# Will this change to a Trainium2 kernel pass its check?

The kernel runs 3 model parts in a row (bertl, mixerl, mpt1b) on the 8 cores of one Trainium2 chip. It is written with Tile and Bass and kept as a source tree under src/, which a build step joins into one file. The check builds it, runs it in the instruction-level simulator with the race detector on, and compares the outputs with a reference. The source before the change passes.

## The change

~~~diff
--- a/src/schedule.py
+++ b/src/schedule.py
@@ -91,7 +91,7 @@
             k.stream.drip(1)
         part(0, 1)
         outproj.project_b(k)
-        k.stream.drip(1)
+        k.stream.drip(2)
         part(1)
         units(2, (0, 1))
         outproj.flip_b(k)
@@ -133,14 +133,14 @@
         behind = link.group(4)
         down(k, "wd", "hidB0", 1, "part7")
         channelnorm.norm(k)
-        k.stream.drip(3)
+        k.stream.drip(2)
         down(k, "wd", "hidB1", 0, "part8")
         channelnorm.flip(k)
         for c in range(4):
             link.gather(a[f"alln{c}"][:], a[f"n1T{c}"][:], "R p k t -> S p R k t")
         channelnorm.keep(k)
         down(k, "wd", "hidB1", 1, "part9")
-        warm(k, 6, 0)
+        warm(k, 3, 0)
         early = link.group(3)
         folds = iter(range(16))
         def unit(name, n_folds, drips=0):
@@ -171,7 +171,7 @@
         unit((3, 0), 0)
         finish.add_first(k)
         finish.finish_first(k, lambda *sums: norm.norm(k, *sums))
-        k.stream.drip(5)
+        k.stream.drip(3)
         for m in range(1, 4):
             unit((3, m), 0)
         norm.flip(k)
@@ -182,7 +182,7 @@
         for j in (4, 5):
             unit(j, 0)
             send_part(k, link, f"mrp{j}", f"mpart{j}", last)
-        k.stream.drip(7)
+        k.stream.drip(9)
         mpt1b_finish.odd_rows(k)
         secondnorm.add_up(k, "B", [6, 7, 8, 9])
         secondnorm.second_norm(k, "B")
~~~

## Review

The diff moves drip counts of k.stream and shortens one warm call in src/schedule.py. The first question is what stands in the first part of the schedule.

~~~text
$ cat -n src/schedule.py | sed -n '1,80p'
1	from concourse.mybir import EngineType
2	from src.bertl import config as bertl
3	from src.bertl import loads as bertl_loads
4	from src.bertl import outproj, residual, secondnorm
5	from src.bertl import plan as bertl_plan
6	from src.bertl.attention import group_a, group_b
7	from src.common import consts, gain, layout, mlp, plan, rows, stream
8	from src.common.arena import Arena, plan_of
9	from src.common.ctx import Ctx
10	from src.common.exchange import Link
11	from src.common import output
12	from src.common.section import Sems
13	from src.common.warm import warm
14	from src.mixerl import channelnorm, finish, tokenmix, tokennorm
15	from src.mixerl import config as mixerl
16	from src.mixerl import loads as mixerl_loads
17	from src.mixerl import plan as mixerl_plan
18	from src.mpt1b import config as mpt1b
19	from src.mpt1b import finish as mpt1b_finish
20	from src.mpt1b import fold, norm
21	from src.mpt1b import loads as mpt1b_loads
22	from src.mpt1b import plan as mpt1b_plan
23	def run(tc, ins, outs):
24	    k = Ctx(tc, ins, outs)
25	    k.a = Arena(tc.nc, plan_of([plan.PLAN, bertl_plan.PLAN, mixerl_plan.PLAN, mpt1b_plan.PLAN]))
26	    k.sems, k.stream = Sems(tc), stream.Stream(k)
27	    k.every = output.buffers(k)
28	    with tc.manual_schedule():
29	        tc.nc.scalar.preload_act_table_set("natural_log_exp_and_others")
30	        bertl_loads.head(k)
31	        rows.table(k, 4)
32	        consts.matrices(k)
33	        bertl_loads.value_bias(k)
34	        consts.other_heads(k)
35	        mixerl_loads.rows(k)
36	        bertl_loads.rest(k)
37	        bertl_loads.vectors(k, "vecs1", mixerl.VECS)
38	        mixerl_loads.weights(k)
39	        rows.broadcast(k, *("r_" + n for n, _ in (*bertl_loads.ROWS, *mixerl_loads.ROWS)))
40	        bertl_loads.own_rows(k)
41	        mixerl_loads.later(k)
42	        for part in ((0, 1), (0, 0), (1, 0), (1, 1)):
43	            mpt1b_loads.up(k, *part)
44	        mpt1b_loads.down(k)
45	        first_link(k)
46	        second_link(k)
47	        third_link(k)
48	        fourth_link(k)
49	def up(k, w, x, hid, m, layer, drips=0):
50	    cols, col = ("cols0", bertl.COL["b_up"]) if layer == "bertl" else ("cols1", mixerl.COL["b_c0up"])
51	    mlp.up(k, k.a[w], k.a[x], k.a[hid], m, k.a[cols], col)
52	    k.stream.drip(drips)
53	def down(k, w, hid, j, part, drips=0):
54	    mlp.down(k, k.a[w], k.a[hid], j, k.a[part])
55	    k.stream.drip(drips)
56	def send_part(k, link, dst, src, group=None):
57	    link.scatter(k.a[dst][:], k.a[src][:], "R (S q) n -> S (R q) n", group=group, S=8)
58	def rows_out(k, link, i, first, last, src):
59	    output.gather_rows(link, k.every[i][128 * first : 128 * last, :], src)
60	def store_tiles(k, i, first, last):
61	    out, src = (t[128 * first : 128 * last, :].rearrange("(a e) c -> e a c", e=16) for t in (k.outs[i], k.every[i]))
62	    output.store(k, out, src)
63	def first_link(k):
64	    a = k.a
65	    with Link(k, "attention", 5, [a[n][:] for n in ("recvA", "recvB", *(f"allxA{c}" for c in range(3)))]) as link:
66	        group_a(k)
67	        link.scatter(a["recvA"][:], a["mixA"][:], "R p S t -> S p R t")
68	        residual.start_a(k)
69	        k.stream.drip(10)
70	        group_b(k)
71	        for c in range(3):
72	            link.gather(a[f"allxA{c}"][:], a[f"x1TA{c}"][:], "R p k t -> S p R k t")
73	        link.scatter(a["recvB"][:], a["mixB"][:], "R p S t -> S p R t")
74	        k.nc.scalar.preload_act_table_set("gelu_apprx_tanh_and_others")
75	        residual.biases(k)
76	        residual.keep(k, "A")
77	def second_link(k):
78	    a = k.a
79	    outs = [a[n][:] for n in ("allxA3", "allxB0", "allxB1", *(f"rp{j}" for j in range(6)), "ht", "ot")]
80	    with Link(k, "tokens", 10, [*outs, k.every[0][0:768, :]]) as link:
~~~

Those lines showed the start up to second_link, with k.stream built at line 26 and drip(10) at line 69; the changed drips lie further down. The next question is what stands around the changed drips and the warm call in the next links.

~~~text
$ cat -n src/schedule.py | sed -n '80,159p'
80	    with Link(k, "tokens", 10, [*outs, k.every[0][0:768, :]]) as link:
81	        def units(c, ms, drips=0):
82	            for m in ms:
83	                up(k, "wu", f"allxA{c}", f"hidA{c}", m, "bertl", drips)
84	        early = link.group(4)
85	        def part(j, drips=0):
86	            c, at = layout.chunk(j, bertl.CHUNKS)
87	            down(k, "wd", f"hidA{c}", at, f"part{j}", drips)
88	            send_part(k, link, f"rp{j}", f"part{j}", early if j < 4 else None)
89	        for c in range(2):
90	            mlp.ups(k, a["wu"], a[f"allxA{c}"], a[f"hidA{c}"], a["cols0"], bertl.COL["b_up"], c)
91	            k.stream.drip(1)
92	        part(0, 1)
93	        outproj.project_b(k)
94	        k.stream.drip(1)
95	        part(1)
96	        units(2, (0, 1))
97	        outproj.flip_b(k)
98	        for name in ("A3", "B0", "B1"):
99	            link.gather(a["allx" + name][:], a["x1T" + name][:], "R p k t -> S p R k t")
100	        consts.columns(k, "vecs1", "cols1", 6)
101	        consts.selectors(k)
102	        residual.keep(k, "B")
103	        units(2, (2, 3))
104	        for j in range(2, 5):
105	            part(j)
106	        units(3, range(4))
107	        secondnorm.add_kept(k)
108	        part(5)
109	        k.pid = k.nc.sync.partition_id()
110	        k.pid_both = k.nc.partition_id([EngineType.SP, EngineType.Activation])
111	        secondnorm.add_up(k, "A", [0, 1, 2, 3])
112	        secondnorm.add_up(k, "A", [4])
113	        gain.start_fold(k, "cwu", "cols1", mixerl.COL["b_c0"], mixerl.COL["b_c0up"], 0)
114	        secondnorm.add_up(k, "A", [5])
115	        k.stream.drip(7)
116	        secondnorm.second_norm(k, "A")
117	        tokennorm.norm(k)
118	        link.scatter(a["ht"][:], a["h"][:], "R (j q) (S c) -> S (R q) j c", hold=True, S=8, q=16)
119	        gain.finish_fold(k, "cwu", "cols1", mixerl.COL["g_c0"])
120	        for j in (0, 3):
121	            rows_out(k, link, 0, j, j + 3, a["y0A"][16 * j : 16 * j + 48])
122	        for i in range(2):
123	            for m in range(4):
124	                up(k, "wu", f"allxB{i}", f"hidB{i}", m, "bertl")
125	        down(k, "wd", "hidB0", 0, "part6")
126	        tokenmix.sums(k)
127	        tokenmix.mix(k)
128	        link.scatter(a["ot"][:], a["o2"][:], "R (S q) j c -> S (j q) (R c)", hold=True, S=8, q=16)
129	def third_link(k):
130	    a = k.a
131	    outs = (*(f"alln{c}" for c in range(4)), *(f"mrp{j}" for j in range(6)), *(f"rp{j}" for j in range(6, 10)), "palln0", "palln1")
132	    with Link(k, "channels", 11, [*(a[n][:] for n in outs), k.every[1][0:512, :]]) as link:
133	        behind = link.group(4)
134	        down(k, "wd", "hidB0", 1, "part7")
135	        channelnorm.norm(k)
136	        k.stream.drip(3)
137	        down(k, "wd", "hidB1", 0, "part8")
138	        channelnorm.flip(k)
139	        for c in range(4):
140	            link.gather(a[f"alln{c}"][:], a[f"n1T{c}"][:], "R p k t -> S p R k t")
141	        channelnorm.keep(k)
142	        down(k, "wd", "hidB1", 1, "part9")
143	        warm(k, 6, 0)
144	        early = link.group(3)
145	        folds = iter(range(16))
146	        def unit(name, n_folds, drips=0):
147	            if isinstance(name, tuple):
148	                up(k, "cwu", f"alln{name[0]}", f"mhid{name[0]}", name[1], "mixerl", drips)
149	            else:
150	                c, at = layout.chunk(name)
151	                down(k, "cwd", f"mhid{c}", at, f"mpart{name}", drips)
152	                if name < 4:
153	                    send_part(k, link, f"mrp{name}", f"mpart{name}", early if name < 3 else None)
154	            for _ in range(n_folds):
155	                fold.fold(k, next(folds))
156	        for m in range(4):
157	            unit((0, m), 1)
158	        unit((1, 0), 1)
159	        unit(0, 1)
~~~

The import at line 7 of src/schedule.py names stream in src.common. The question is what one drip issues, on which queue, and what happens to pieces left over or asked for too often.

~~~text
$ cat -n src/common/stream.py | sed -n '1,80p'
1	RING = 8
2	class Stream:
3	    def __init__(self, k):
4	        self.k, self.n, self.waiting = k, 0, []
5	        self.ring, self.turn_of_ring = [k.tc.alloc_semaphore(f"load_{i}") for i in range(RING)], 0
6	        self.softs = 0
7	        self.gate_sem, self.gates = k.tc.alloc_semaphore("gate"), 0
8	    def _next(self, n=1):
9	        at = self.turn_of_ring
10	        self.turn_of_ring += n
11	        return [(at + i) % RING for i in range(n)]
12	    def _soft(self):
13	        self.softs += 1
14	        return self.k.tc.alloc_semaphore(f"load_soft{self.softs}")
15	    def _section(self, done):
16	        self.n += 1
17	        return self.k.tc.tile_critical(name=f"load{self.n}", done=done)
18	    def load(self, tensor, parts, queue=None):
19	        sem = self._soft() if queue is self.k.nc.gpsimd else self.ring[self._next()[0]]
20	        with self._section({(sem, 16 * len(parts)): [tensor[:]]}):
21	            for out, src in parts:
22	                (queue or self.k.nc.sync).dma_start(out=out, in_=src).then_inc(sem, 16)
23	    def indirect(self, tensors, start):
24	        sem = self._soft()
25	        with self._section({(sem, 16): [t[:] for t in tensors]}):
26	            start().then_inc(sem, 16)
27	    def rows(self, pairs):
28	        sem = self.ring[self._next()[0]]
29	        with self._section({(sem, 16 * len(pairs)): [t[:] for t, _ in pairs]}):
30	            for tensor, src in pairs:
31	                self.k.nc.sync.dma_start(out=tensor[0:1, :], in_=src[:].unsqueeze(0)).then_inc(sem, 16)
32	    def _pieces(self, tensor, src):
33	        kt, m = tensor.shape[1], tensor.shape[2]
34	        rows = src[:, :].rearrange("(k p) m -> p k m", p=128)
35	        step = max(1, 1024 // m)
36	        return [(tensor, tensor[:, i : i + step, :], rows[:, i : i + step, :]) for i in range(0, kt, step)]
37	    def _load(self, pieces, gate=False):
38	        k, sems, counts, done = self.k, self.ring, [0] * RING, {}
39	        with self._section(done):
40	            if gate:
41	                self._gate()
42	            for r, (tensor, out, src) in zip(self._next(len(pieces)), pieces):
43	                if counts[r]:
44	                    k.nc.sync.wait_ge(sems[r], counts[r])
45	                k.nc.sync.dma_start(out=out, in_=src).then_inc(sems[r], 16)
46	                counts[r] += 16
47	                done.setdefault((sems[r], counts[r]), []).append(tensor[:])
48	    def weight(self, tensor, src, when=None):
49	        (when or self.now)(self._pieces(tensor, src))
50	    def _gate(self):
51	        self.gates += 1
52	        self.k.nc.tensor.nop().then_inc(self.gate_sem, 1)
53	        self.k.nc.sync.wait_ge(self.gate_sem, self.gates)
54	    def turn(self):
55	        with self._section({}):
56	            self._gate()
57	    def now(self, pieces):
58	        self._load(list(pieces))
59	    def later(self, pieces):
60	        self.waiting += pieces
61	    def drip(self, n=1):
62	        if n and self.waiting:
63	            self._load(self.waiting[:n], True)
64	            del self.waiting[:n]
~~~

stream.py lines 37 to 64 show drip issuing the next waiting pieces on nc.sync behind a gate on nc.tensor, with a wait on repeated counters; line 1 sets RING = 8. The counts in the drip calls sum to 36 pieces on both sides (10+1+1+1+1+7+3+5+7 before, 10+1+1+1+2+7+2+3+9 after). Which tensors are queued through later, and in what order?

~~~text
$ grep -rnE '\.later|\.weight\(|\.drip|waiting|stream\.(load|rows|indirect|now|turn)|\bwarm\(' src
src/mpt1b/loads.py:8:    k.stream.later(_up(k, h, i))
src/mpt1b/loads.py:11:        k.stream.later(_block(k, f"pwd{i}", k.ins["mpt1b_w_down"], 0, 512 * i))
src/bertl/loads.py:9:    k.stream.load(k.a[vecs], loads, queue)
src/bertl/loads.py:11:    a, ins, load = k.a, k.ins, k.stream.load
src/bertl/loads.py:23:    k.stream.load(k.a["bv"], [(k.a["bv"][0:1, :], k.ins["bertl_b_v"][:].unsqueeze(0))], k.nc.gpsimd)
src/bertl/loads.py:29:    stream.rows([(a["r_" + n], ins["bertl_" + src]) for n, src in ROWS])
src/bertl/loads.py:31:        stream.weight(a[n], ins["bertl_" + src])
src/schedule.py:41:        mixerl_loads.later(k)
src/schedule.py:52:    k.stream.drip(drips)
src/schedule.py:55:    k.stream.drip(drips)
src/schedule.py:69:        k.stream.drip(10)
src/schedule.py:91:            k.stream.drip(1)
src/schedule.py:94:        k.stream.drip(1)
src/schedule.py:115:        k.stream.drip(7)
src/schedule.py:136:        k.stream.drip(3)
src/schedule.py:143:        warm(k, 6, 0)
src/schedule.py:164:                k.stream.turn()
src/schedule.py:174:        k.stream.drip(5)
src/schedule.py:185:        k.stream.drip(7)
src/schedule.py:191:    assert not k.stream.waiting
src/common/warm.py:8:def warm(k, n, pair):
src/common/stream.py:4:        self.k, self.n, self.waiting = k, 0, []
src/common/stream.py:60:        self.waiting += pieces
src/common/stream.py:62:        if n and self.waiting:
src/common/stream.py:63:            self._load(self.waiting[:n], True)
src/common/stream.py:64:            del self.waiting[:n]
src/common/rows.py:27:        k.stream.indirect([tensor, index], lambda: nc.gpsimd.indirect_dma_start(
src/mixerl/loads.py:3:    k.stream.rows([(k.a["r_" + n], k.ins["mixerl_" + src]) for n, src in ROWS])
src/mixerl/loads.py:6:        k.stream.weight(k.a[n], k.ins["mixerl_" + src])
src/mixerl/loads.py:8:    k.stream.weight(k.a["cwd"], k.ins["mixerl_w_c0down"], k.stream.later)
~~~

The grep showed that src/mixerl/loads.py line 8 and src/mpt1b/loads.py lines 8 and 11 feed the waiting list. What pieces do the mpt1b loads add, and in which order?

~~~text
$ cat -n src/mpt1b/loads.py | sed -n '1,30p'
1	def _block(k, name, src, row, col):
2	    for i, w in enumerate(k.a.pieces(name, 4)):
3	        r = row + 256 * i
4	        yield w, w[:], src[r : r + 256, col : col + 512].rearrange("(k p) m -> p k m", p=128)
5	def _up(k, h, i):
6	    return _block(k, f"pwu{h}{i}", k.ins["mpt1b_w_up"], 1024 * i, 512 * h)
7	def up(k, h, i):
8	    k.stream.later(_up(k, h, i))
9	def down(k):
10	    for i in (1, 2, 0, 3):
11	        k.stream.later(_block(k, f"pwd{i}", k.ins["mpt1b_w_down"], 0, 512 * i))
~~~

The waiting list receives cwd from mixerl first and then the mpt1b weights. At which offsets, shapes and phases does the mpt1b plan place the pwu and pwd tiles?

~~~text
$ cat -n src/mpt1b/plan.py | sed -n '1,70p'
1	from src.common.ctx import BF, F32
2	from src.mpt1b.config import PARTS, PIECES
3	PLAN = {
4	    "odd": (6144, (128, 2, 128), BF, 4, 5),
5	    "fold0": (137728, (128, 512), F32, 4, 4),
6	    "fold1": (139776, (128, 512), F32, 4, 4),
7	    "phid": (96768, (128, 8, 2, 128), BF, 5, 5),
8	    "pn": (36864, (96, 1024), BF, 4, 5),
9	}
10	for _n, _at, _first in (("00", 145920, 1), ("01", 179200, 1), ("10", 154112, 2), ("11", 162304, 2)):
11	    for _i in range(4):
12	        PLAN[f"pwu{_n}.{_i}"] = (_at + 2048 * _i, (128, 2, 512), BF, _first, 5)
13	for _i, (_at, _first) in enumerate(((187904, 4), (198144, 3), (51200, 4), (59392, 4))):
14	    for _j in range(4):
15	        PLAN[f"pwd{_i}.{_j}"] = (_at + 2048 * _j, (128, 2, 512), BF, _first, 5)
16	for _i in range(2):
17	    PLAN[f"palln{_i}"] = (127488 + 2048 * _i, (128, 8, 4, 32), BF, 4, 5)
18	    PLAN[f"pnT{_i}"] = (80128 + 256 * _i, (128, 4, 32), BF, 4, 5)
19	for _i, (_, _, _c0, _w) in enumerate(PIECES):
20	    _at = 1024 * (_i - (_c0 > 0)) + 2 * _c0
21	    PLAN[f"prp{_i}"] = (100864 + _at, (128, _w), BF, 5, 5)
22	    PLAN[f"ppart{_i}"] = (109056 + _at, (128, _w), BF, 5, 5)
23	_at = 10240
24	for _j, (_n, _pieces, _) in enumerate(PARTS):
25	    _w = sum(PIECES[_i][3] for _i in _pieces)
26	    PLAN["all_y2" + _n] = (_at, (128, _w), BF, 5, 5)
27	    PLAN["y2" + _n] = (67584 + 256 * _j, (128, 128), BF, 5, 5)
28	    _at += 2 * _w
~~~

The waiting list starts with cwd, whose length depends on its shape. What offset, shape and phase has cwd, and which other mixerl tiles lie near the streamed weights?

~~~text
$ cat -n src/mixerl/plan.py | sed -n '1,75p'
1	from src.common.ctx import BF, F32
2	from src.common.layout import CHUNKS
3	PLAN = {
4	    "wtu": (6144, (128, 6, 512), BF, 0, 3),
5	    "wtd": (12288, (128, 4, 768), BF, 0, 3),
6	    "cwu": (18432, (128, 8, 512), BF, 0, 4),
7	    "cwd": (26624, (128, 4, 1024), BF, 0, 4),
8	    "r_gt": (79872, (128, 128), BF, 0, 4),
9	    "r_bt": (81920, (128, 128), BF, 0, 4),
10	    "wsum": (608, (128, 4), F32, 2, 3),
11	    "r_bcd": (83968, (96, 1024), BF, 0, 4),
12	    "ht": (4544, (128, 6, 128), BF, 1, 3),
13	    "ot": (194048, (96, 1024), BF, 1, 3),
14	    "x1m": (174592, (96, 1024), F32, 3, 4),
15	    "h": (187904, (96, 1024), BF, 3, 3),
16	    "h1": (189952, (128, 4, 128), BF, 3, 3),
17	    "o2": (190976, (128, 6, 128), BF, 3, 3),
18	    "n1": (196096, (96, 1024), BF, 3, 3),
19	    "y1": (196096, (96, 1024), BF, 4, 5),
20	    "kept": (34816, (64, 1024), BF, 4, 4),
21	}
22	for _i, (_a, _b) in enumerate(CHUNKS):
23	    PLAN[f"n1T{_i}"] = (206848 + 256 * _a, (128, 8, 16 * (_b - _a)), BF, 3, 4)
24	    PLAN[f"alln{_i}"] = (88576 + 2048 * _a, (128, 8, 8, 16 * (_b - _a)), BF, 3, 4)
25	    PLAN[f"mhid{_i}"] = (109056 + 1024 * _a, (128, 4, _b - _a, 128), BF, 4, 4)
26	for _j, _at in enumerate((67584, 69632, 71680, 77824, 133632, 135680)):
27	    PLAN[f"mpart{_j}"] = (115200 + 2048 * _j, (128, 1024), BF, 4, 4)
28	    PLAN[f"mrp{_j}"] = (_at, (128, 1024), BF, 4, 4)
~~~

Streamed weights may take bytes that bertl tiles leave. What offset, shape and phase do the bertl tiles have?

~~~text
$ cat -n src/bertl/plan.py | sed -n '1,80p'
1	from src.bertl.config import CHUNKS
2	from src.common.ctx import BF, F32
3	PLAN = {
4	    "part": (4384, (128, 10, 2, 2), F32, 0, 1),
5	    "bv": (4544, (128, 128), BF, 0, 0),
6	    "neg": (4800, (128, 10, 2), F32, 0, 0),
7	    "wo": (34816, (128, 8, 1024), BF, 0, 2),
8	    "wu": (51200, (128, 8, 512), BF, 0, 3),
9	    "wd": (59392, (128, 4, 1024), BF, 0, 3),
10	    "recvA": (86016, (128, 8, 80), BF, 0, 1),
11	    "recvB": (87296, (128, 8, 80), BF, 0, 2),
12	    "y0B": (86016, (64, 1024), BF, 4, 5),
13	    "xT0": (129536, (128, 8, 640), BF, 0, 0),
14	    "xT1": (139776, (128, 8, 640), BF, 0, 0),
15	    "s": (133632, (128, 1024), F32, 1, 3),
16	    "t": (137728, (128, 1024), F32, 1, 3),
17	    "s2": (141824, (128, 1024), F32, 1, 4),
18	    "t2": (170496, (128, 1024), F32, 2, 4),
19	    "wq": (150016, (128, 8, 128), BF, 0, 0),
20	    "wk": (152064, (128, 8, 128), BF, 0, 0),
21	    "wv": (154112, (128, 8, 128), BF, 0, 0),
22	    "q0": (156160, (128, 1280), BF, 0, 1),
23	    "q1": (158720, (128, 1280), BF, 0, 1),
24	    "k0": (161280, (128, 1280), BF, 0, 1),
25	    "k1": (163840, (128, 1280), BF, 0, 1),
26	    "v": (168960, (128, 10, 256), BF, 0, 1),
27	    "nm": (174080, (128, 10, 128), BF, 0, 1),
28	    "mixA": (176640, (128, 8, 80), BF, 0, 1),
29	    "mixB": (177920, (128, 8, 80), BF, 0, 1),
30	    "xbB": (187904, (80, 1024), F32, 0, 2),
31	    "xoA": (202240, (80, 1024), BF, 0, 1),
32	    "xoB": (204288, (80, 1024), BF, 0, 1),
33	    "nrmB": (192000, (80, 1024), BF, 1, 2),
34	    "nrmA": (196096, (80, 1024), BF, 1, 2),
35	    "r_bab": (198144, (96, 1024), F32, 0, 2),
36	    "y0A": (209408, (96, 1024), BF, 2, 4),
37	}
38	for _i, _n in enumerate(("bo", "ga", "ba", "gm", "bm", "bd")):
39	    PLAN["r_" + _n] = (67584 + 2048 * _i, (96, 1024), BF, 0, 4 if _n in ("gm", "bm") else 2)
40	for _i, (_a, _b) in enumerate(CHUNKS):
41	    PLAN[f"x1TA{_i}"] = (206336 + 256 * _a, (128, 8, 16 * (_b - _a)), BF, 1, 1) if _a < 5 else (178176, (128, 8, 16), BF, 2, 2)
42	    PLAN[f"allxA{_i}"] = (88576 + 2048 * _a, (128, 8, 8, 16 * (_b - _a)), BF, 0, 2)
43	    PLAN[f"hidA{_i}"] = (203264 + 1024 * _a, (128, 4, _b - _a, 128), BF, 2, 2)
44	for _i in range(2):
45	    PLAN[f"x1TB{_i}"] = (202240 + 512 * _i, (128, 8, 32), BF, 2, 2)
46	    PLAN[f"allxB{_i}"] = (100864 + 4096 * _i, (128, 8, 8, 32), BF, 0, 3)
47	    PLAN[f"hidB{_i}"] = (38912 + 2048 * _i, (128, 4, 2, 128), BF, 3, 3)
48	for _i in range(4):
49	    PLAN[f"p{_i}"] = (109056 + 2048 * _i, (128, 2, 512), BF, 1, 1)
50	for _i, _n in enumerate(("ls", "rec")):
51	    PLAN[_n] = (117248 + 2048 * _i, (128, 512), F32, 1, 1)
52	    PLAN[_n + "1"] = (166400 + 1024 * _i, (128, 256), F32, 1, 1)
53	for _j in range(10):
54	    PLAN[f"x{_j}"] = (109056 + 2048 * _j, (128, 1024), BF, 0, 0)
55	for _j in range(6):
56	    PLAN[f"part{_j}"] = (109056 + 2048 * _j, (128, 1024), BF, 2, 3)
57	    PLAN[f"rp{_j}"] = (121344 + 2048 * _j, (128, 1024), BF, 1, 3)
58	for _j in range(4):
59	    PLAN[f"part{6 + _j}"] = (43008 + 2048 * _j, (128, 1024), BF, 3, 4)
60	    PLAN[f"rp{6 + _j}"] = (100864 + 2048 * _j, (128, 1024), BF, 4, 4)
~~~

Schedule lines 41 to 44 and the loads order the waiting list as cwd 0 to 3, pwu01, pwu00, pwu10 12 to 15, pwu11, pwd1 20 to 23, pwd2, pwd0, pwd3 32 to 35. Hazards opened: pwu10.2 over q0 and q1 earlier, pwd1.1 over r_bab earlier, pwd2.3 and pwd0.0 later, nine pieces on eight ring counters. The plan puts pwd1.1 at 200192 to 202240, the second half of r_bab (198144, 4096 bytes per row). Which lines read or write r_bab?

~~~text
$ grep -rnE 'r_bab|alloc_sbuf|pwd|pwu|"q0"|"q1"|\[f"q|alloc_semaphore' src
src/mpt1b/plan.py:12:        PLAN[f"pwu{_n}.{_i}"] = (_at + 2048 * _i, (128, 2, 512), BF, _first, 5)
src/mpt1b/plan.py:15:        PLAN[f"pwd{_i}.{_j}"] = (_at + 2048 * _j, (128, 2, 512), BF, _first, 5)
src/mpt1b/fold.py:7:    (w, w2), tmp, f2 = (a[f"pwu{h}{j}.{f // 2}"] for j in range(2)), a[f"fold{i % 2}"], f % 2
src/mpt1b/loads.py:6:    return _block(k, f"pwu{h}{i}", k.ins["mpt1b_w_up"], 1024 * i, 512 * h)
src/mpt1b/loads.py:11:        k.stream.later(_block(k, f"pwd{i}", k.ins["mpt1b_w_down"], 0, 512 * i))
src/bertl/probs.py:24:            mm = nc.tensor.matmul(a.pairs[i][:, h, cols], lhsT=a[f"k{h}"][:, 128 * key : 128 * key + 128], rhs=a[f"q{h}"][:, queries], start=True, stop=True)
src/bertl/plan.py:22:    "q0": (156160, (128, 1280), BF, 0, 1),
src/bertl/plan.py:23:    "q1": (158720, (128, 1280), BF, 0, 1),
src/bertl/plan.py:35:    "r_bab": (198144, (96, 1024), F32, 0, 2),
src/bertl/attention.py:79:            s.ends(m, a[f"q{h}"], a[f"k{h}"], a["ident"])
src/bertl/scores.py:15:                lhsT = a[f"q{h}"][:, (5 * b + i0 + t) * 128 : (5 * b + i0 + t + 1) * 128]
src/bertl/scores.py:43:    first = s.act.mark(nc.scalar.copy(out=a["q0"][64:66, cols], in_=a.bank(i)[64:66, : n * 128]))
src/bertl/scores.py:44:    k.free[i] = s.act.mark(nc.scalar.copy(out=a["q1"][0:2, cols], in_=a.bank(i)[0:2, : n * 128]))
src/bertl/residual.py:20:        add(k, "r_bab", "r_ba", "r_bd")
src/bertl/residual.py:32:            m = s.dve.mark(v.tensor_tensor(out=kept(k, g), in0=x, in1=a["r_bab"][:rows], op=ALU.add))
src/bertl/residual.py:34:            s.dve.wait(norms.affine(k, s.dve, x, t, x, mean, r, a["r_ga"][:rows], a["r_bab"][:rows]))
src/bertl/residual.py:36:        s.ends(m, a[sn], a[tn], a["nrmA"] if g == "A" else a[f"ln{i}"], a["r_ga"], a["r_bab"])
src/schedule.py:197:        started = [mlp.begin(k, a.pieces("pwu00", 4), halves, m) for m in range(2)]
src/schedule.py:199:            mlp.up(k, a.pieces(f"pwu{m // 4}0", 4), halves, a["phid"], m, None, 0, wm=m % 4, begun=started[m] if m < 2 else None, q=mpt1b.Q)
src/schedule.py:207:            mlp.down(k, a.pieces(f"pwd{n}", 4), a["phid"], g, a[f"ppart{i}"], c0)
src/schedule.py:221:        output.settle(k, [f"ppart{j}" for j in range(3, 9)] + [f"prp{j}" for j in range(9)] + ["y2" + p for p in parts[-3:]] + ["all_y2" + p for p in parts[:-1]] + [f"pwd{j}.{m}" for j in (0, 2, 3) for m in range(4)], ["sel", "power"])
src/common/section.py:21:        self.sets = [{n: tc.alloc_semaphore(f"{n}_{i}") for n in names} for i in range(3)]
src/common/arena.py:34:            self.placed[name] = self.nc.alloc_sbuf_tensor_at(name, list(shape), dt, offset=BASE + off)
src/common/stream.py:5:        self.ring, self.turn_of_ring = [k.tc.alloc_semaphore(f"load_{i}") for i in range(RING)], 0
src/common/stream.py:7:        self.gate_sem, self.gates = k.tc.alloc_semaphore("gate"), 0
src/common/stream.py:14:        return self.k.tc.alloc_semaphore(f"load_soft{self.softs}")
src/common/consts.py:20:        for name, rows, value in (("q0", slice(64, 128), 0.0), ("q1", slice(0, 64), 0.0), ("k0", slice(64, 128), 1.0), ("k1", slice(0, 64), 1.0), ("nm", slice(0, 128), 0.0)):
~~~

The src grep showed r_bab written in src/bertl/residual.py at line 20, read at lines 32 and 34 and ended at line 36, and pwd1 first read by mlp.down at schedule line 207. Which function holds these lines and is any of them run after the drip(7) at schedule line 115?

~~~text
$ cat -n src/bertl/residual.py | sed -n '1,60p'
1	from src.bertl.config import GROUPS, ROWS
2	from src.common import norms
3	from src.common.ctx import ALU, BF
4	from src.common.section import Section
5	def add(k, out, x, y):
6	    a, s = k.a, k.s
7	    m = s.dve.mark(k.nc.vector.tensor_tensor(out=a[out][:], in0=a[x][:], in1=a[y][: a[x].shape[0]], op=ALU.add))
8	    s.ends(m, a[out], a[x], a[y])
9	def start_a(k):
10	    nc, a = k.nc, k.a
11	    rows, (_, _, _, pair) = GROUPS["A"][1], ROWS["A"]
12	    with Section(k, "start_a") as s:
13	        for n in range(2):
14	            mm = nc.tensor.matmul(a.pairs[pair][:rows, n, :], lhsT=a["ident"][:rows, :rows], rhs=a["xoA"][:, n * 512 : (n + 1) * 512], start=True, stop=False)
15	        m = s.pe.mark(mm)
16	        nc.tensor.keepalive_nop([nc.tensor.lower_ap(a["wo"][:])])
17	        s.ends(m, a["xoA"], a["ident"], a.pairs[pair], a["wo"])
18	def biases(k):
19	    with Section(k, "biases"):
20	        add(k, "r_bab", "r_ba", "r_bd")
21	def kept(k, g):
22	    return k.a[ROWS[g][1]][: GROUPS[g][1]].bitcast(BF)[:, :1024]
23	def keep(k, g):
24	    a, v = k.a, k.nc.vector
25	    rows = GROUPS[g][1]
26	    sn, tn, i, _ = ROWS[g]
27	    mean, r = a[f"ln{i}"][:rows, 12:13], a[f"ln{i}"][:rows, 16:17]
28	    x, t = a[sn][:rows], a[tn][:rows]
29	    with Section(k, "keep" + g) as s:
30	        if g == "A":
31	            s.dve.wait(s.dve.mark(v.tensor_tensor(out=x, in0=a["nrmA"][:], in1=a["r_ga"][:rows], op=ALU.mult)))
32	            m = s.dve.mark(v.tensor_tensor(out=kept(k, g), in0=x, in1=a["r_bab"][:rows], op=ALU.add))
33	        else:
34	            s.dve.wait(norms.affine(k, s.dve, x, t, x, mean, r, a["r_ga"][:rows], a["r_bab"][:rows]))
35	            m = s.dve.mark(v.tensor_copy(out=kept(k, g), in_=x))
36	        s.ends(m, a[sn], a[tn], a["nrmA"] if g == "A" else a[f"ln{i}"], a["r_ga"], a["r_bab"])
~~~

r_bab ends in residual.keep. Piece 14, pwu10.2, now lands on q0 and q1 earlier; which marks end both at attention.py line 79?

~~~text
$ cat -n src/bertl/attention.py | sed -n '25,104p'
25	        for w in ("wq", "wk"):
26	            run(inproj.project(k, w, 0, c0, 320, dve=(1,)))
27	        if c0 == 0:
28	            run(inproj.values(k, 0, t0, n))
29	            run(flips((3, 4), True))
30	    other = scores.both(k, 0, ((0, 4), (4, 1)))
31	    main, last = flips((5, 6, 7, 8, 9), False), inproj.values(k, 0, t0, n, dve=True)
32	    for _ in range(5):
33	        run(main, 2)
34	        run(other, 1)
35	    run(other, 1)
36	    run(last, 1)
37	    scores.rows(k)
38	    run(other, 1)
39	    run(last, 1)
40	    run(other)
41	    run(last)
42	def block1(k):
43	    s = k.s
44	    k.max_pairs, k.turn_banks = (0, 2), (2, 3)
45	    read, other = gain.through(k, "wu", "cols0", COL["b_up"], 3), scores.maxima(k, 1, 0, 3)
46	    run(other, 1)
47	    run(inproj.project(k, "wq", 1, 320, 320, bank=7))
48	    gain.scale(k, s.act, "wu", "cols0", COL["g_a"], read)
49	    v = inproj.values(k, 1, 0, 4)
50	    run(v, 2)
51	    run(other, 1)
52	    run(v, 1)
53	    run(other, 1)
54	    run(v)
55	    run(other)
56	    run(inproj.values(k, 1, 4, 1))
57	    s.ends(s.pe.last(), *(k.a[n] for n in ("wq", "wk", "wv", "xT0", "xT1", "v", "bv", "ones")))
58	def group_a(k):
59	    a = k.a
60	    with Section(k, "attention") as s:
61	        block0(k)
62	        late = chain(*(inproj.project(k, w, 1, c0, 320, dve=(0, 1), bank=bank) for w, c0, bank in (("wk", 0, 7), ("wk", 320, 6), ("wq", 0, 7))))
63	        for i in probs.pipeline(k, (0, 1), late):
64	            scores.rows(k, bank=6) if i == 1 else None
65	        residual.add(k, "xoA", "xoA", "r_bo")
66	        probs.divide(k, 0, 1)
67	        s.makes(k.mixed, a["mixA"])
68	        p = [f"p{i}" for i in range(4)]
69	        s.ends(k.sums[1], *(a[n] for n in (*(f"x{j}" for j in range(10)), *p, "vecs0", "cols0", "bias")))
70	        s.ends(s.act.last(), *(a[n] for n in (*p, "ls", "rec", "ls1", "rec1")))
71	        block1(k)
72	        leave(k)
73	        s.ends(s.dve.last(), *(a[n] for n in ("rec", "rec1", "bias")))
74	        s.ends(s.act.last(), a["v"])
75	def leave(k):
76	    a, s = k.a, k.s
77	    for h in range(2):
78	        for m in (*k.qk_ready[1, h], *(k.row_ready[t][h] for t in k.row_ready), k.scored):
79	            s.ends(m, a[f"q{h}"], a[f"k{h}"], a["ident"])
80	    for bank in range(8):
81	        for mark in k.free[bank] if isinstance(k.free[bank], list) else [k.free[bank]]:
82	            if mark:
83	                s.ends(mark, a.pairs[bank // 2])
84	def group_b(k):
85	    a = k.a
86	    with Section(k, "group_b") as s:
87	        other = scores.maxima(k, 1, 3, 2)
88	        def between(n, r):
89	            if (n, r) in ((0, 0), (0, 1), (0, 5)):
90	                run(other, 1)
91	            if (n, r) == (1, 0):
92	                run(other)
93	            if (n, r) in ((0, 2), (1, 2)):
94	                scores.rows(k)
95	        made = outproj.project(k, "A", between)
96	        outproj.norm(k, "A", made)
97	        for i in probs.pipeline(k, (2, 3)):
98	            if i == FLIP_AT:
99	                outproj.flip(k, "A")
100	                residual.add(k, "xbB", "xoB", "r_bo")
101	        p = [a[f"p{i}"] for i in range(4)]
102	        s.ends(k.sums[3], *p, a["v"])
103	        s.ends(s.act.last(), *p)
104	        probs.divide(k, 2, 3)
~~~

leave at attention.py lines 75 to 79 ends q0 and q1. Does group_b end q0 and q1 too?

~~~text
$ cat -n src/bertl/attention.py | sed -n '84,135p'
84	def group_b(k):
85	    a = k.a
86	    with Section(k, "group_b") as s:
87	        other = scores.maxima(k, 1, 3, 2)
88	        def between(n, r):
89	            if (n, r) in ((0, 0), (0, 1), (0, 5)):
90	                run(other, 1)
91	            if (n, r) == (1, 0):
92	                run(other)
93	            if (n, r) in ((0, 2), (1, 2)):
94	                scores.rows(k)
95	        made = outproj.project(k, "A", between)
96	        outproj.norm(k, "A", made)
97	        for i in probs.pipeline(k, (2, 3)):
98	            if i == FLIP_AT:
99	                outproj.flip(k, "A")
100	                residual.add(k, "xbB", "xoB", "r_bo")
101	        p = [a[f"p{i}"] for i in range(4)]
102	        s.ends(k.sums[3], *p, a["v"])
103	        s.ends(s.act.last(), *p)
104	        probs.divide(k, 2, 3)
105	        s.makes(k.mixed, a["mixB"])
106	        leave(k)
107	        for line in (s.act, s.dve):
108	            s.ends(line.last(), *(a[n] for n in ("ls", "rec", "ls1", "rec1")))
~~~

Those lines show that leave ends both q tiles in group_b (attention.py 106). Order, counts and the list length are settled by lines read. What does the check say of the changed kernel?

## Verdict

1. The change moves pieces between drips and shortens warm. Drips sum to 36 on both sides (10+1+1+1+1+7+3+5+7 and 10+1+1+1+2+7+2+3+9), equal to cwd 4 + pwu 16 + pwd 16, so the assert at schedule.py 191 holds.
2. Earlier pieces: 14 (pwu10.2, 158208 to 160256) lies on q0 and q1. Their last users are in group_b, whose leave ends both (attention.py 75-79, 106).
3. Piece 21 (pwd1.1, 200192 to 202240) lies on r_bab, last read in residual.keep B, schedule line 102, ended at residual.py 36, ahead of line 115.
4. Later pieces: 27 (pwd2.3) and 28 (pwd0.0) come at line 185, still before mlp.down at 207. Of the old users, wu and h ended in second_link.
5. Nine pieces on eight counters: piece 35 waits for piece 27's 16 (stream.py 43-44), and done lists 16 and 32. drip(10) takes the same path. Each gate waits for a PE nop traced before it.
6. The aliased write of piece 14 or 21 weighs most; it stays ordered. Timing effects likely alter speed only.

Forecast: passes.

## The check

~~~text
tile_stack_bertl_mixerl_mpt1b.py: 41 modules, 1649 lines
Relative error of output 0 in the simulator: 3.665e-03
Relative error of output 1 in the simulator: 5.349e-03
Relative error of output 2 in the simulator: 6.154e-03
1 passed
~~~

## What the pass rests on

The check showed that the changed kernel passes with output errors up to 6.154e-03. The nine-piece drip is the new shape: pieces 27 and 35 share one ring counter in one section. What does the check report when the wait between these two loads is taken away there alone?

In Stream._load, lines 43 and 44 of src/common/stream.py make nc.sync wait until the first load on a ring counter has added 16 before the ninth piece uses that counter. In the last drip, pwd2.3 and pwd3.3 share a counter, with values 16 and 32 in done. Without the wait both loads can be in flight together. The condition on the waiting list keeps the wait in drip(10).

~~~diff
--- a/src/common/stream.py
+++ b/src/common/stream.py
@@ -40,7 +40,7 @@
             if gate:
                 self._gate()
             for r, (tensor, out, src) in zip(self._next(len(pieces)), pieces):
-                if counts[r]:
+                if counts[r] and len(self.waiting) > 9:
                     k.nc.sync.wait_ge(sems[r], counts[r])
                 k.nc.sync.dma_start(out=out, in_=src).then_inc(sems[r], 16)
                 counts[r] += 16
~~~

A semaphore race is likely: the detector should name a load_ ring semaphore whose value 16 can be met by increments of either pwd2.3 or pwd3.3; the build itself likely accepts the kernel.

~~~text
tile_stack_bertl_mixerl_mpt1b.py: 41 modules, 1649 lines
Relative error of output 0 in the simulator: 3.665e-03
Relative error of output 1 in the simulator: 5.349e-03
Relative error of output 2 in the simulator: 6.154e-03
1 passed
~~~

The check passed without that wait, so it reported nothing for the two loads that share a counter; why is not shown by its output. The count under which done lists the ninth piece remains. What does the check report when pwd3.3 is listed at 16, the value that pwd2.3 alone reaches?

In Stream._load, line 47 of src/common/stream.py lists each piece at its own count, so in the last drip pwd3.3 is finished at 32 while pwd2.3 on the same counter is finished at 16. mlp.down at schedule line 207 gets its wait from this entry. Listed at 16, with 32 kept as an empty key, pwd3.3 counts as finished once pwd2.3 has landed, and its matmul on PE is no longer ordered behind the load of pwd3.3.

~~~diff
--- a/src/common/stream.py
+++ b/src/common/stream.py
@@ -44,7 +44,8 @@
                     k.nc.sync.wait_ge(sems[r], counts[r])
                 k.nc.sync.dma_start(out=out, in_=src).then_inc(sems[r], 16)
                 counts[r] += 16
-                done.setdefault((sems[r], counts[r]), []).append(tensor[:])
+                done.setdefault((sems[r], 16 if len(self.waiting) == 9 else counts[r]), []).append(tensor[:])
+                done.setdefault((sems[r], counts[r]), [])
     def weight(self, tensor, src, when=None):
         (when or self.now)(self._pieces(tensor, src))
     def _gate(self):
~~~

A data race is likely: the race detector should report pwd3.3, written by the ninth load on SP's queue and read by a PE matmul of mlp.down or by the keepalive of settle, with nothing that orders them.

~~~text
tile_stack_bertl_mixerl_mpt1b.py: 41 modules, 1650 lines
E   concourse.bass_interp.WorkerRaceCondition: Worker process crashed during simulation: 1 (exit code 1), 2 (exit code 1), 3 (exit code 1), 4 (exit code 1), 6 (exit code 1), 7 (exit code 1), 8 (exit code 1)
E   Worker 1 raised bass_rust.RaceCondition: Single-core race (core 0)
E   READ(timed_kernel/pwd3.3_418) without proper synchronization with prior op WRITE(timed_kernel/pwd3.3_418) that updates load_7 to 240, but this READ only waited on load_7 >= 224. The prior op is SDMA packets on HWDGE queue of SP (qSPDynamicHW) engines 0,1,2,3,4,5,6,7,8,9,10,11,12,13,14,15 (#93 on engine 0).
E   Prior Instruction I-2940 :  SP DMACopy wait:S[load_7]>=224 out=[dt.bfloat16@timed_kernel/pwd3.3_418_set:[[1024, 128], [512, 2], [1, 512]]] in=[dt.bfloat16@mpt1b_w_down_set+1574400:[[2048, 128], [262144, 2], [1, 512]]] queue=qSPDynamicHW mode=Copy oob_is_err=True cce_op=AluOpType.bypass single_packet=False ant_dge_precooked=True  update:S[load_7]+=16 layer=timed_kernel
E   Current Instruction I-3313 :  PE Matmult out=[dt.float32@pair0_set:[[1024, 128], [1, 512]]] in=[dt.bfloat16@timed_kernel/pwd3.3_418_set:[[1024, 128], [1, 512]], dt.bfloat16@timed_kernel/phid_3022_set+1536:[[2048, 128], [1, 128]]] start_tensor_calc=False stop_tensor_calc=False tile_size=(128, 128) tile_position=(0, 0)  layer=timed_kernel
E   Prior WRITE AP: PhysicalAccessPattern(ap=[[1024, 128], [512, 2], [1, 512]], offset=0, dtype=dt.bfloat16, dynamic_ap_info=None, memref='timed_kernel/pwd3.3_418', memsetref='timed_kernel/pwd3.3_418_set', shape_register=None, bass_ap=None)
E   Current READ AP: PhysicalAccessPattern(ap=[[1024, 128], [1, 512]], offset=0, dtype=dt.bfloat16, dynamic_ap_info=None, memref='timed_kernel/pwd3.3_418', memsetref='timed_kernel/pwd3.3_418_set', shape_register=None, bass_ap=None)
E   Shadow view of prior WRITE:1722
E   Shadow view of current READ:844
E   Prior Instruction Traceback:
E     File "test_sim_stack_bertl_mixerl_mpt1b.py", line 1161, in test_tile_stack_bertl_mixerl_mpt1b
E       _rtest()
E     File "test_sim_stack_bertl_mixerl_mpt1b.py", line 867, in test_tile_stack_bertl_mixerl_mpt1b
E       _ret = tile_stack_bertl_mixerl_mpt1b_kernel(tc, ins, outs)
E     File "src/main.py:6, in tile_stack_bertl_mixerl_mpt1b_kernel
E       schedule__run(tc, ins, outs)
E     File "src/schedule.py:47, in schedule__run
E       schedule__third_link(k)
E     File "src/schedule.py:185, in schedule__third_link
E       k.stream.drip(9)
E     File "src/common/stream.py:64, in drip
E       self._load(self.waiting[:n], True)
E     File "src/common/stream.py:45, in _load
E       k.nc.sync.dma_start(out=out, in_=src).then_inc(sems[r], 16)
E   Current Instruction Traceback:
E     File "test_sim_stack_bertl_mixerl_mpt1b.py", line 1161, in test_tile_stack_bertl_mixerl_mpt1b
E       _rtest()
E     File "test_sim_stack_bertl_mixerl_mpt1b.py", line 867, in test_tile_stack_bertl_mixerl_mpt1b
E       _ret = tile_stack_bertl_mixerl_mpt1b_kernel(tc, ins, outs)
E     File "src/main.py:6, in tile_stack_bertl_mixerl_mpt1b_kernel
E       schedule__run(tc, ins, outs)
E     File "src/schedule.py:48, in schedule__run
E       schedule__fourth_link(k)
E     File "src/schedule.py:207, in schedule__fourth_link
E       common_mlp__down(k, a.pieces(f"pwd{n}", 4), a["phid"], g, a[f"ppart{i}"], c0)
E     File "src/common/mlp.py:67, in common_mlp__down
E       mm = nc.tensor.matmul(bank, lhsT=hid[:, f, j, :], rhs=common_mlp___tile(w, f, slice(first + cols.start, first + cols.stop)), start=f == 0, stop=f == kt - 1)
E   caused by RuntimeError: in instruction I-3313: OpDebugInfo(OpDebugInfoData { op_name: None, tensorizer_id: None, filename: Some("tile_stack_bertl_mixerl_mpt1b.py"), lineno: Some(988), bass_funcname: Some("common_mlp__down"), kernel_name: Some("test_tile_stack_bertl_mixerl_mpt1b:timed_kernel"), 
E   (The other workers' errors are in this exception's `raised`, and on stderr.)
1 failed
~~~

## Why

The drip counts still add up to 36 pieces, and the changed kernel passed. In its last drip pwd2.3 and pwd3.3 share a ring counter, and src/common/stream.py line 47 lists each at its own count. Listing pwd3.3 at 16 instead of 32 gave a RaceCondition: a PE matmul of mlp.down waited only for load_7 >= 224, while the load of pwd3.3 brings it to 240. The runs do not isolate the moved loads of pwu10.2, pwd1.1, pwd2.3 and pwd0.0, nor the shorter warm.

The first try slipped in expecting a semaphore race without the wait of lines 43 and 44 in the last drip; that kernel passed, and the output does not show why.

In these runs the kernel held with each streamed tile listed at the count its own load reaches, and raced with pwd3.3 listed at an earlier load's count.

Read before the verdict: src/schedule.py:1-80, src/schedule.py:80-159, src/common/stream.py:1-80, src/mpt1b/loads.py:1-30, src/mpt1b/plan.py:1-70, src/mixerl/plan.py:1-75, src/bertl/plan.py:1-80, src/bertl/residual.py:1-60, src/bertl/attention.py:25-104, src/bertl/attention.py:84-135.
